# Will this change to a Trainium2 kernel pass its check?

The kernel runs 3 model parts in a row (tinystar, lstm, stablelm) on the 8 cores of one Trainium2 chip. It is written with Tile and Bass and kept as a source tree under src/, which a build step joins into one file. The check builds it, runs it in the instruction-level simulator with the race detector on, and compares the outputs with a reference. The source before the change passes.

## The change

~~~diff
--- a/src/tinystar/ffn.py
+++ b/src/tinystar/ffn.py
@@ -3,7 +3,7 @@
 from src.common.types import P, Act
 from src.common.warm import warm
 from src.tinystar.config import B_M, B_UP, BLOCKS, D, EPS, G_M, KT, PARTS, UT
-from src.tinystar.project import keep, normed, sums
+from src.tinystar.project import leave, normed, round_off
 UP_BANKS = (4, 5, 0, 1, 4, 5)
 def chain(s, out, lhs, weights, part, ready, start, stop):
     n = 6 * len(weights)
@@ -12,22 +12,31 @@
         s.arrived(s.pe, weights[k // 6])
         last = s.lanes.nc.tensor.matmul(out, lhsT=lhs[:, k, :], rhs=weights[k // 6][:, k % 6, part], start=start and k == 0, stop=stop and k == n - 1)
     return last
+def bank(arena, h):
+    return arena.bank(2 + h)[:, 0:PARTS[h].stop - PARTS[h].start]
 def own(s, arena, c, p, l, x, lhs, weights, row, h, ready=lambda k: None, stop=True):
-    nc, part, out = s.lanes.nc, PARTS[h], sums(arena)[h]
+    nc, part, out = s.lanes.nc, PARTS[h], bank(arena, h)
     for i, t in enumerate(x):
         nc.tensor.matmul(out, lhsT=c.ident[:], rhs=t[:, part], start=i == 0, stop=False)
     chain(s, out, lhs, weights, part, ready, False, False)
-    return s.pe.mark(nc.tensor.matmul(out, lhsT=c.ones[:, 0:P], rhs=p.rows[l][:, row + part.start:row + part.stop], start=False, stop=stop))
+    n = s.pe.mark(nc.tensor.matmul(out, lhsT=c.ones[:, 0:P], rhs=p.rows[l][:, row + part.start:row + part.stop], start=False, stop=stop))
+    s.done(s.pe, arena.pairs[1])
+    return n
 def residual(s, arena, p, ends, y=None):
     counts = []
-    for h, (part, n, ps) in enumerate(zip(PARTS, ends, sums(arena))):
-        lane = s.dve if y is None or h else s.act
-        lane.wait(s.pe, n)
+    for h, (part, n) in enumerate(zip(PARTS, ends)):
+        ps = bank(arena, h)
         if y is None:
-            counts.append((lane, lane.mark(s.lanes.nc.vector.bn_stats(p.st[:, h, :], ps))))
+            s.dve.wait(s.pe, n)
+            n = s.dve.mark(s.lanes.nc.vector.bn_stats(p.st[:, h, :], ps))
+            s.done(s.dve, arena.pairs[1])
+            moves.copy_after(s, s.act, p.x32[:, part], ps, (s.dve, n))
+            s.hand(s.act, p.x32)
+            s.done(s.act, arena.pairs[1])
         else:
-            counts.append((lane, moves.copy(s, lane, y[:, part], ps)))
-        s.done(lane, arena.pairs[1])
+            lane = s.dve if h else s.act
+            counts.append((lane, moves.copy_after(s, lane, y[:, part], ps, (s.pe, n))))
+            s.done(lane, arena.pairs[1])
     return counts
 def statistics(s, arena, c, p, rhs):
     awake = lambda n: warm(s, arena, 0, c.ident[:], rhs, n)
@@ -70,19 +79,20 @@
         statistics(s, arena, c, p, w_o[:, 0, 0:512])
         p.slots.free(s, w_o)
         stream.pump(s, loads[0])
-        s.done(s.pe, *x, p.mix, p.rows[l], c.ones, pairs[1], c.ident)
+        s.done(s.pe, *x, p.mix, p.rows[l], c.ones, c.ident)
     norm.power(lanes, c, p)
     ups, downs = ([p.slots.take() for _ in range(BLOCKS)] for _ in range(2))
     with Section(lanes, f"norm{l}") as s:
-        normed(s, arena, c, p, l, G_M, B_M, sums(arena))
+        normed(s, arena, c, p, l, G_M, B_M, p.x32)
         warm(s, arena, 0, c.ident[:], ups[0][:, 0, 0:512], 4)
         for lane in (s.dve, s.act):
             s.hand(lane, p.ht)
-        s.done(s.dve, p.mv, p.rstd, p.xn, p.vec[l], pairs[3])
+        s.done(s.dve, p.mv, p.rstd, p.xn, p.vec[l], p.x32, pairs[3])
         s.done(s.act, p.vec[l], pairs[3])
-        keep(s, arena, p)
+        round_off(s, p)
         s.done(s.pe, p.xn, c.ident, pairs[3], ups[0])
     exchange.to_peer(p.htx[l][:], p.ht[:])
+    leave(lanes, p)
     with Section(lanes, f"up{l}") as s:
         if beside:
             beside(s)
@@ -101,8 +111,9 @@
     with Section(lanes, f"down{l}") as s:
         own(s, arena, c, p, l, p.x, p.hid[:, 0], downs, D, 0, stop=False)
         warm(s, arena, 0, c.ident[:], downs[1][:, 0, 0:512], 4)
-        ends = [s.pe.mark(lanes.nc.tensor.matmul(arena.bank(2 + h)[:, 0:part.stop - part.start], lhsT=c.ident[:], rhs=p.partx[:, part], start=False,
-                                                 stop=True)) for h, part in enumerate(PARTS)]
+        ends = [s.pe.mark(lanes.nc.tensor.matmul(bank(arena, h), lhsT=c.ident[:], rhs=p.partx[:, part], start=False, stop=True))
+                for h, part in enumerate(PARTS)]
+        s.done(s.pe, pairs[1])
         counts = residual(s, arena, p, ends, y)
         if tail:
             tail(s, counts)
@@ -110,5 +121,5 @@
             statistics(s, arena, c, p, downs[1][:, 0, 0:512])
         p.slots.free(s, *downs)
         stream.pump(s, loads[2])
-        s.done(s.pe, p.hid, p.partx, *p.x, p.rows[l], pairs[1], c.ident, c.ones)
+        s.done(s.pe, p.hid, p.partx, *p.x, p.rows[l], c.ident, c.ones)
 
--- a/src/tinystar/layers.py
+++ b/src/tinystar/layers.py
@@ -5,6 +5,8 @@
     for l in range(LAYERS):
         project.run(lanes, arena, c, p, l)
         exchange.gather(p.kvall[l][:], p.kv[:])
+        if l:
+            project.leave(lanes, p)
         if l == 0:
             start.later(lanes, arena, c, p, gap)
         attend.run(lanes, arena, c, p, l, stream, (14, 16)[l])
--- a/src/tinystar/plan.py
+++ b/src/tinystar/plan.py
@@ -30,6 +30,7 @@
         self.inv = act.take("ts_inv", [P, 4], F32)
         self.quotient = act.take("ts_quotient", [P, 4, E], BF16)
         self.mix = act.take("ts_mix", [P, KT, P], BF16)
+        self.x32 = act.take("ts_x32", [P, D], F32)
         self.hid = act.take("ts_hid", [P, 2, UT, P], BF16)
         self.tokens = arena.region("act", skip=37 * 1024).take("ts_tokens", [P, D], BF16)
         const = arena.region("const", skip=2048)
--- a/src/tinystar/project.py
+++ b/src/tinystar/project.py
@@ -3,20 +3,15 @@
 from src.common.types import P, Act, Alu
 from src.common.warm import warm
 from src.tinystar.config import B_A, B_KV, B_Q, E, G_A, KT, PARTS, PER, ROWS, SCALE
-Q_BANKS = (4, 5, 1, 6, 7, 0)
-def sums(arena):
-    return [arena.bank(2 + h)[:, 0:part.stop - part.start] for h, part in enumerate(PARTS)]
-def keep(s, arena, p):
-    high, low = p.x
-    for part, ps in zip(PARTS, sums(arena)):
-        n = moves.copy_after(s, s.act, high[:, part], ps, (s.dve, s.dve.n))
-        s.dve.wait(s.act, n)
-        s.dve.mark(s.lanes.nc.vector.tensor_tensor(low[:, part], ps, high[:, part], Alu.subtract))
-    for lane in (s.act, s.dve):
-        s.done(lane, *p.x, arena.pairs[1])
+Q_BANKS = (4, 5, 1, 2, 3, 6)
+def round_off(s, p):
+    moves.copy(s, s.act, p.x[0][:], p.x32[:])
+    s.done(s.act, *p.x[:1], p.x32)
+def leave(lanes, p):
+    lanes.nc.gpsimd.tensor_tensor(p.x[1][:], p.x32[:], p.x[0][:], Alu.subtract)
 def normed(s, arena, c, p, l, gain, bias, x):
     vec = p.vec[l]
-    ready = max(norm.centre(s, p.xn[:, part], t, p) for part, t in zip(PARTS, x))
+    ready = max(norm.centre(s, p.xn[:, part], x[:, part], p) for part in PARTS)
     tiles = []
     for h, (lane, ks) in enumerate(((s.dve, range(4)), (s.act, range(4, KT)))):
         ps = arena.bank16(6 + h)
@@ -37,7 +32,6 @@
     s.dve.wait(s.pe, n)
     s.dve.mark(s.lanes.nc.vector.tensor_scalar(p.kv[:], out, p.vec[l][:, B_KV:B_KV + 1], None, Alu.add))
     s.hand(s.dve, p.kv)
-    s.give(0, s.dve)
     s.done(s.dve, arena.pairs[0])
     s.done(s.pe, p.wkv[l], arena.pairs[0])
 def queries(s, arena, p, l, w, tiles):
@@ -57,20 +51,21 @@
                 lane.mark(nc.scalar.activation(dst, src, Act.Identity, bias=bias, scale=SCALE))
             s.give(bank, lane)
             s.done(lane, arena.pairs[bank // 2])
-    s.done(s.pe, p.ht, *(arena.pairs[i] for i in (0, 2, 3)))
+    s.done(s.pe, p.ht, *arena.pairs)
     s.done(s.dve, p.qt, p.vec[l])
     s.done(s.act, p.qt, p.vec[l])
 def run(lanes, arena, c, p, l):
     norm.power(lanes, c, p)
     with Section(lanes, f"project{l}") as s:
-        tiles = normed(s, arena, c, p, l, G_A, B_A, sums(arena) if l else [p.tokens[:, part] for part in PARTS])
-        s.done(s.dve, p.mv, p.xn, *([] if l else [p.tokens]))
+        x = p.x32 if l else p.tokens
+        tiles = normed(s, arena, c, p, l, G_A, B_A, x)
+        s.done(s.dve, p.mv, p.xn, x)
         keys_values(s, arena, p, l, tiles)
         s.done(s.pe, p.xn, c.ident)
         w = p.slots.take()
         queries(s, arena, p, l, w, tiles)
         if l:
-            keep(s, arena, p)
+            round_off(s, p)
         s.claim(s.pe, 5)
         warm(s, arena, 5, c.ident[:], w[:, 0, 0:512], 10)
         p.slots.free(s, w)
~~~

## Review

The diff adds the tile p.x32 to plan.py, taken from the act region after p.mix and before p.hid, and hands it between sections. This look reads src/tinystar/plan.py around that hunk: at which offsets does the act region place its tiles, and does p.tokens with its fixed skip of 37 * 1024 lie beyond or inside the shifted tiles?

~~~text
$ cat -n src/tinystar/plan.py | sed -n '1,60p'
1	from src.common.stream import Slots
2	from src.common.types import BF16, F32, P
3	from src.tinystar.config import B_Q, D, E, G_M, GROUPS, JT, KT, LAYERS, UT, VECTORS
4	class Plan:
5	    def __init__(self, arena):
6	        act = arena.region("act")
7	        self.x = [act.take(f"ts_x{name}", [P, D], BF16) for name in ("h", "l")]
8	        self.kvall = [act.take("ts_kvall0", [P, 8, P], BF16)]
9	        wkv = [act.at]
10	        self.wkv = [act.take("ts_wkv0", [P, KT, P], BF16)]
11	        act = arena.region("act", skip=12 * 1024)
12	        self.kvall.append(act.take("ts_kvall1", [P, 8, P], BF16))
13	        wkv.append(act.at)
14	        self.wkv.append(act.take("ts_wkv1", [P, KT, P], BF16))
15	        self.xn = act.take("ts_xn", [P, D], BF16)
16	        self.ht = act.take("ts_ht", [P, KT, P], BF16)
17	        self.qt = act.take("ts_qt", [P, GROUPS, 512], BF16)
18	        self.kt = act.take("ts_kt", [P, JT, P], BF16)
19	        self.kv = act.take("ts_kv", [P, P], BF16)
20	        self.vrow = act.take("ts_vrow", [P, JT, P], BF16)
21	        self.vt = act.take("ts_vt", [P, JT, E + 2], BF16)
22	        self.st = act.take("ts_st", [P, 2, 6], F32)
23	        self.mv = act.take("ts_mv", [P, 2], F32)
24	        self.rstd = act.take("ts_rstd", [P, 1], F32)
25	        self.top = act.take("ts_top", [P, 12], BF16)
26	        pt = act.at
27	        self.pt = [act.take(f"ts_pt{i}", [P, 512], BF16) for i in range(4)]
28	        self.htx = [arena.place(f"ts_htx{l}", [P, KT, P], BF16, at) for l, at in enumerate(wkv)]
29	        self.part, self.partx = (arena.place(f"ts_{name}", [P, D], BF16, pt + at) for name, at in (("part", 0), ("partx", 2048)))
30	        self.inv = act.take("ts_inv", [P, 4], F32)
31	        self.quotient = act.take("ts_quotient", [P, 4, E], BF16)
32	        self.mix = act.take("ts_mix", [P, KT, P], BF16)
33	        self.hid = act.take("ts_hid", [P, 2, UT, P], BF16)
34	        self.tokens = arena.region("act", skip=37 * 1024).take("ts_tokens", [P, D], BF16)
35	        const = arena.region("const", skip=2048)
36	        self.mask = const.take("ts_mask", [P, 2 * P], BF16)
37	        late = arena.region("act", skip=43904)
38	        assert act.at <= late.at
39	        self.maskt = late.take("ts_maskt", [P, 2, P], BF16)
40	        self.rows = [const.take(f"ts_rows{l}", [P, 2 * D], BF16) for l in range(LAYERS)]
41	        self.vrows = [const.take(f"ts_vrows{l}", [VECTORS - B_Q, P], BF16) for l in range(LAYERS)]
42	        self.vec16 = [const.take(f"ts_vec16{l}", [P, G_M], BF16) for l in range(LAYERS)]
43	        self.other16 = [const.take(f"ts_other16{l}", [P, B_Q - G_M], BF16) for l in range(LAYERS)]
44	        self.vec = [const.take(f"ts_vec{l}", [P, VECTORS], F32) for l in range(LAYERS)]
45	        ring = arena.region("ring")
46	        self.slots = Slots([ring.take(f"ts_w{i}", [P, 6, D], BF16) for i in range(7)])
~~~

The lines show p.x, p.kvall[0] and p.wkv[0] placed from the start of the act region, the tiles from p.kvall[1] on from an offset of 12 * 1024, p.tokens fixed at 37 * 1024, and an assertion that act.at stays at or below the late region at 43904; they do not yet show which tile p.tokens covers, since D, GROUPS, JT, E and UT are unknown. The import in plan.py points to src/tinystar/config.py: what are all the values there?

~~~text
$ grep -rnE = src/tinystar/config.py
1:LAYERS = 2
2:TOKENS, D, HEADS, E, FFN = 1024, 768, 12, 64, 3072
3:KT = D // 128
4:UT = FFN // 2 // 128
5:BLOCKS = UT // KT
6:EPS = 1e-5
7:SCALE = 0.125
8:NEG = -1e30
9:JT = 8
10:PARTS = (slice(0, 512), slice(512, D))
11:GROUPS, PER = 3, 4
12:ROWS = 32
13:G_A, B_A, G_M, B_M, B_UP, B_Q, B_KV = 0, 6, 12, 18, 24, 36, 48
14:VECTORS = 49
~~~

With D 768, KT 6, UT 12, GROUPS 3, JT 8 and E 64, the tile sizes from 12288 on put p.x32 at about 33668 to 36740 and p.hid at 36740 to 42884 before any rounding of addresses. That stays clear of p.tokens at 37888 for p.x32, and below 43904. Following arena.region in plan.py: which other lines of src/ place tiles in the act region, or use p.tokens?

~~~text
$ grep -rnE 'region\(|arena\.place\(|skip=|\.tokens|maskt|def bank|def bank16|\.pairs\b|def take|def place' src
src/duet.py:55:    def taken(self, half):
src/duet.py:79:        tokens, store = lambda: self.outputs.tokens(self.exchange, ls), self.outputs
src/tinystar/start.py:25:    moves.copy_after(s, s.act, p.maskt[:].rearrange("p j n -> p (j n)"), ps, (s.pe, n))
src/tinystar/start.py:27:    s.done(s.act, p.maskt, arena.pairs[3])
src/tinystar/start.py:28:    s.done(s.pe, arena.pairs[3])
src/tinystar/start.py:31:    gap = arena.region("act", skip=36 * 1024).take("gap", [P, 2 * P], F32)
src/tinystar/start.py:41:        norm.stats(s, [p.tokens[:, part] for part in PARTS], p, EPS)
src/tinystar/start.py:42:        s.done(s.dve, p.tokens)
src/tinystar/start.py:44:        s.done(s.pe, arena.pairs[2], c.ident)
src/tinystar/start.py:45:        s.done(s.dve, arena.pairs[2])
src/tinystar/start.py:59:        s.done(s.pe, arena.pairs[2], c.ident)
src/tinystar/start.py:60:        s.done(s.dve, arena.pairs[2])
src/tinystar/project.py:16:        s.done(lane, *p.x, arena.pairs[1])
src/tinystar/project.py:41:    s.done(s.dve, arena.pairs[0])
src/tinystar/project.py:42:    s.done(s.pe, p.wkv[l], arena.pairs[0])
src/tinystar/project.py:59:            s.done(lane, arena.pairs[bank // 2])
src/tinystar/project.py:60:    s.done(s.pe, p.ht, *(arena.pairs[i] for i in (0, 2, 3)))
src/tinystar/project.py:66:        tiles = normed(s, arena, c, p, l, G_A, B_A, sums(arena) if l else [p.tokens[:, part] for part in PARTS])
src/tinystar/project.py:67:        s.done(s.dve, p.mv, p.xn, *([] if l else [p.tokens]))
src/tinystar/plan.py:6:        act = arena.region("act")
src/tinystar/plan.py:11:        act = arena.region("act", skip=12 * 1024)
src/tinystar/plan.py:28:        self.htx = [arena.place(f"ts_htx{l}", [P, KT, P], BF16, at) for l, at in enumerate(wkv)]
src/tinystar/plan.py:29:        self.part, self.partx = (arena.place(f"ts_{name}", [P, D], BF16, pt + at) for name, at in (("part", 0), ("partx", 2048)))
src/tinystar/plan.py:34:        self.tokens = arena.region("act", skip=37 * 1024).take("ts_tokens", [P, D], BF16)
src/tinystar/plan.py:35:        const = arena.region("const", skip=2048)
src/tinystar/plan.py:37:        late = arena.region("act", skip=43904)
src/tinystar/plan.py:39:        self.maskt = late.take("ts_maskt", [P, 2, P], BF16)
src/tinystar/plan.py:45:        ring = arena.region("ring")
src/tinystar/ffn.py:30:        s.done(lane, arena.pairs[1])
src/tinystar/ffn.py:64:    pairs = arena.pairs
src/tinystar/ffn.py:68:        x = p.x if l else [p.tokens]
src/tinystar/attend.py:75:        mask = p.maskt[:, unit[0] % 2:unit[0] % 2 + len(unit), :]
src/tinystar/attend.py:124:        s, p, (b01, b23, b45, b67) = self.s, self.p, self.arena.pairs
src/tinystar/attend.py:125:        s.done(s.pe, p.qt, p.kt, p.kvall[self.l], p.vrow, p.vt, p.top, p.mask, p.maskt, p.quotient, self.c.ident, *p.pt, b01, b23, b45, b67)
src/tinystar/load.py:7:    return s.load(lane, p.tokens[:], view.rearrange("i c d -> i (c d)"), p.tokens)
src/common/warm.py:7:        s.done(s.pe, arena.pairs[bank // 2])
src/common/arena.py:15:    def take(self, name, shape, dtype):
src/common/arena.py:22:        return self.arena.place(name, shape, dtype, at)
src/common/arena.py:28:        self.pairs = [nc.alloc_psum_tensor(f"banks{2 * i}{2 * i + 1}", [P, 1024], F32) for i in range(4)]
src/common/arena.py:29:    def place(self, name, shape, dtype, at):
(107 lines in all)
~~~

The printed part shows start.py line 31 placing gap at 36 * 1024 and load.py line 7 loading p.tokens; the listing was cut at 40 of 107 lines, so it does not show every user. The diff orders p.x32 through s.hand and s.done, and the sections order the banks through s.done, s.claim and s.give: in which file and on which lines are those defined, together with the copies in moves and the arena banks?

~~~text
$ grep -rnE 'def (hand|done|claim|give|mark|wait|arrived|copy|copy_after|centre|stats|power|warm|bank|bank16|to_peer|gather|__enter__|__exit__)\b' src
src/duet.py:22:    def warm(self, n):
src/tinystar/attend.py:16:    def claim(self, *banks):
src/common/norm.py:3:def stats(s, chunks, p, eps):
src/common/norm.py:14:def power(lanes, c, p):
src/common/norm.py:16:def centre(s, out, x, p):
src/common/warm.py:1:def warm(s, arena, bank, lhs, rhs, n):
src/common/moves.py:9:def copy(s, lane, out, in_):
src/common/moves.py:12:def copy_after(s, lane, out, in_, *counts):
src/common/arena.py:34:    def bank(self, i, n=1):
src/common/arena.py:37:    def bank16(self, i, n=1):
src/common/order.py:4:    def mark(self, inst, by=1):
src/common/order.py:8:    def wait(self, other, n):
src/common/order.py:36:    def __enter__(self):
src/common/order.py:42:    def done(self, lane, *tensors):
src/common/order.py:45:    def hand(self, lane, *tensors, skip=0):
src/common/order.py:52:    def give(self, what, lane, n=None):
src/common/order.py:54:    def claim(self, lane, *what):
src/common/order.py:58:    def arrived(self, lane, tensor):
src/common/order.py:67:    def __exit__(self, *args):
src/common/exchange.py:9:    def __enter__(self):
src/common/exchange.py:12:    def __exit__(self, *args):
src/common/exchange.py:16:    def gather(self, every, mine, pattern="R p f -> S p R f", hold=False):
src/common/exchange.py:21:    def to_peer(self, other, mine):
~~~

The grep places mark, wait, done, hand, give, claim, arrived and the exit of a section in src/common/order.py, lines 4 to 67, and the copies in src/common/moves.py lines 9 and 12. This look reads order.py: what does done give up for a tensor, and what happens to a claim without a give?

~~~text
$ cat -n src/common/order.py | sed -n '1,80p'
1	class Lane:
2	    def __init__(self, engine, sem):
3	        self.engine, self.sem, self.n, self.seen = engine, sem, 0, {}
4	    def mark(self, inst, by=1):
5	        inst.then_inc(self.sem, by)
6	        self.n += by
7	        return self.n
8	    def wait(self, other, n):
9	        if n > self.seen.get(other, 0):
10	            self.engine.wait_ge(other.sem, n)
11	            self.seen[other] = n
12	    def wait_self(self):
13	        self.wait(self, self.n)
14	class Lanes:
15	    def __init__(self, tc, dmas):
16	        nc = tc.nc
17	        self.tc, self.nc = tc, nc
18	        self.spare = [tc.alloc_semaphore(f"dma{i}") for i in range(dmas)]
19	        self.pe = Lane(nc.tensor, tc.alloc_semaphore("lane_pe"))
20	        self.act = Lane(nc.scalar, tc.alloc_semaphore("lane_act"))
21	        self.dve = Lane(nc.vector, tc.alloc_semaphore("lane_dve"))
22	        self.pool = Lane(nc.gpsimd, tc.alloc_semaphore("lane_pool"))
23	        self.sp = Lane(nc.sync, None)
24	        self.dmas = []
25	    def dma(self):
26	        lane = Lane(None, self.spare.pop(0))
27	        self.dmas.append(lane)
28	        return lane
29	class Section:
30	    def __init__(self, lanes, name):
31	        self.lanes, self.name, self.keys, self.credits, self.arrivals = lanes, name, {}, {}, {}
32	        self.ends, self.hands, self.banks = {}, [], {}
33	        self.pe, self.act, self.dve, self.pool, self.sp = lanes.pe, lanes.act, lanes.dve, lanes.pool, lanes.sp
34	    def _all(self):
35	        return [self.pe, self.act, self.dve, self.pool, self.sp, *self.lanes.dmas]
36	    def __enter__(self):
37	        for lane in self._all():
38	            lane.n, lane.seen = 0, {}
39	        self.guard = self.lanes.tc.tile_critical(name=self.name, done=self.keys)
40	        self.guard.__enter__()
41	        return self
42	    def done(self, lane, *tensors):
43	        self.banks.update({(lane, t.name): (lane.n, t) for t in tensors if t.name.startswith("banks")})
44	        self.ends.setdefault(lane, {}).update((t.name, t) for t in tensors if not t.name.startswith("banks"))
45	    def hand(self, lane, *tensors, skip=0):
46	        self.hands.append((lane, lane.n + skip, tensors))
47	    def alone(self, c, lane, *tensors):
48	        self.hand(lane, *tensors)
49	        lane.mark(lane.engine.copy(c.spark[:], c.minus_half[:]) if lane is self.act else lane.engine.engine_nop())
50	    def early(self, lane, *tensors):
51	        lane.engine.clobber_nop([lane.engine.lower_ap(t[:]) for t in tensors])
52	    def give(self, what, lane, n=None):
53	        self.credits.setdefault(what, []).append((lane, lane.n if n is None else n))
54	    def claim(self, lane, *what):
55	        for one in what:
56	            for other, n in self.credits.pop(one, ()):
57	                lane.wait(other, n)
58	    def arrived(self, lane, tensor):
59	        for dma, n in self.arrivals.get(tensor.name, ()):
60	            lane.wait(dma, n)
61	    def load(self, lane, out, in_, *tensors, engine=None, run=None):
62	        cap = {"max_dma_last_dim": run} if run else {}
63	        n = lane.mark((engine or self.lanes.nc.sync).dma_start(out=out, in_=in_, **cap), 16)
64	        if tensors:
65	            self.done(lane, *tensors)
66	        return n
67	    def __exit__(self, *args):
68	        if args[0] is None:
69	            for (lane, _), (n, bank) in self.banks.items():
70	                self.keys.setdefault((lane.sem, n), []).append(bank[:])
71	            for lane, n, tensors in self.hands:
72	                self.keys.setdefault((lane.sem, min(n, lane.n)), []).extend(t[:] for t in tensors)
73	            for lane in self._all():
74	                if lane.n:
75	                    self.keys.setdefault((lane.sem, lane.n), []).extend(t[:] for t in self.ends.get(lane, {}).values())
76	        return self.guard.__exit__(*args)
~~~

order.py lines 42 to 46 and 67 to 76 show that done on a bank pair records the count at that moment, done on another tensor records the final count of the lane, and hand records the count at the hand; a claim without a give waits for nothing. The new Q_BANKS and the dropped give(0) in project.py depend on that. Which reads gave banks 2, 3 and 6, and which lane empties each bank?

~~~text
$ cat -n src/tinystar/project.py | sed -n '6,78p'
6	Q_BANKS = (4, 5, 1, 6, 7, 0)
7	def sums(arena):
8	    return [arena.bank(2 + h)[:, 0:part.stop - part.start] for h, part in enumerate(PARTS)]
9	def keep(s, arena, p):
10	    high, low = p.x
11	    for part, ps in zip(PARTS, sums(arena)):
12	        n = moves.copy_after(s, s.act, high[:, part], ps, (s.dve, s.dve.n))
13	        s.dve.wait(s.act, n)
14	        s.dve.mark(s.lanes.nc.vector.tensor_tensor(low[:, part], ps, high[:, part], Alu.subtract))
15	    for lane in (s.act, s.dve):
16	        s.done(lane, *p.x, arena.pairs[1])
17	def normed(s, arena, c, p, l, gain, bias, x):
18	    vec = p.vec[l]
19	    ready = max(norm.centre(s, p.xn[:, part], t, p) for part, t in zip(PARTS, x))
20	    tiles = []
21	    for h, (lane, ks) in enumerate(((s.dve, range(4)), (s.act, range(4, KT)))):
22	        ps = arena.bank16(6 + h)
23	        n = norm.turn(s, c, 6 + h, ps, [p.xn[:, k::KT] for k in ks], ready)
24	        lane.wait(s.pe, n)
25	        for i, k in enumerate(ks):
26	            out = norm.scale(s, lane, p.ht[:, k, :], ps[:, i * P:(i + 1) * P], vec[:, gain + k:gain + k + 1], vec[:, bias + k:bias + k + 1])
27	            tiles.append((lane, out))
28	    return tiles
29	def chain(s, out, weights, p, tiles):
30	    for k in range(KT):
31	        s.pe.wait(*tiles[k])
32	        last = s.lanes.nc.tensor.matmul(out, lhsT=weights(k), rhs=p.ht[:, k, :], start=k == 0, stop=k == KT - 1)
33	    return s.pe.mark(last)
34	def keys_values(s, arena, p, l, tiles):
35	    out = arena.bank(0)[:, 0:P]
36	    n = chain(s, out, lambda k: p.wkv[l][:, k, :], p, tiles)
37	    s.dve.wait(s.pe, n)
38	    s.dve.mark(s.lanes.nc.vector.tensor_scalar(p.kv[:], out, p.vec[l][:, B_KV:B_KV + 1], None, Alu.add))
39	    s.hand(s.dve, p.kv)
40	    s.give(0, s.dve)
41	    s.done(s.dve, arena.pairs[0])
42	    s.done(s.pe, p.wkv[l], arena.pairs[0])
43	def queries(s, arena, p, l, w, tiles):
44	    nc = s.lanes.nc
45	    for n, bank in enumerate(Q_BANKS):
46	        out = arena.bank(bank)[:, 0:P]
47	        s.claim(s.pe, bank)
48	        ready = chain(s, out, lambda k: w[:, k, n * P:(n + 1) * P], p, tiles)
49	        for half, lane in enumerate((s.act, s.dve)):
50	            h, rows = 2 * n + half, slice(half * E, (half + 1) * E)
51	            dst = p.qt[0:E, h // PER, :].rearrange("p (m h i) -> p m h i", h=PER, i=ROWS)[:, :, h % PER, :]
52	            src, bias = out[rows].rearrange("p (m i) -> p m i", i=ROWS), p.vec[l][rows, B_Q + h:B_Q + h + 1]
53	            lane.wait(s.pe, ready)
54	            if half:
55	                lane.mark(nc.vector.tensor_scalar(dst, src, SCALE, bias, Alu.mult, Alu.add))
56	            else:
57	                lane.mark(nc.scalar.activation(dst, src, Act.Identity, bias=bias, scale=SCALE))
58	            s.give(bank, lane)
59	            s.done(lane, arena.pairs[bank // 2])
60	    s.done(s.pe, p.ht, *(arena.pairs[i] for i in (0, 2, 3)))
61	    s.done(s.dve, p.qt, p.vec[l])
62	    s.done(s.act, p.qt, p.vec[l])
63	def run(lanes, arena, c, p, l):
64	    norm.power(lanes, c, p)
65	    with Section(lanes, f"project{l}") as s:
66	        tiles = normed(s, arena, c, p, l, G_A, B_A, sums(arena) if l else [p.tokens[:, part] for part in PARTS])
67	        s.done(s.dve, p.mv, p.xn, *([] if l else [p.tokens]))
68	        keys_values(s, arena, p, l, tiles)
69	        s.done(s.pe, p.xn, c.ident)
70	        w = p.slots.take()
71	        queries(s, arena, p, l, w, tiles)
72	        if l:
73	            keep(s, arena, p)
74	        s.claim(s.pe, 5)
75	        warm(s, arena, 5, c.ident[:], w[:, 0, 0:512], 10)
76	        p.slots.free(s, w)
77	        c.table(s, Act.Exp)
78	        s.done(s.dve, p.ht, p.rstd)
~~~

Lines 48 to 59 of project.py show s.act and s.dve each reading half of every bank, with a give and a done per bank, and lines 31 and 36 show the key and value matmuls already waiting for all turned tiles; nothing in these lines gives banks 2, 3 or 6 before queries. In the diff p.x32 is written in residual and read in ffn.py: in which order do own, residual, statistics, norm and down run there?

~~~text
$ cat -n src/tinystar/ffn.py | sed -n '32,111p'
32	def statistics(s, arena, c, p, rhs):
33	    awake = lambda n: warm(s, arena, 0, c.ident[:], rhs, n)
34	    awake(6)
35	    s.pe.wait(s.dve, s.dve.n)
36	    awake(4)
37	    norm.finish_stats(s, p, EPS)
38	    s.pe.wait(s.dve, s.dve.n)
39	    awake(3)
40	def up(s, arena, p, l, weights, side, counts):
41	    nc, ht = s.lanes.nc, (p.ht, p.htx[l])[side]
42	    for g, bank in enumerate(UP_BANKS[3 * side:3 * side + 3]):
43	        if side and g:
44	            s.pe.wait(s.act, counts[0, 4 * g - 1])
45	        for t in range(4 * g, 4 * g + 4):
46	            i, w = t % 4, weights[t // 6][:, :, t % 6::6]
47	            for k in range(KT):
48	                last = nc.tensor.matmul(arena.bank(bank)[:, i * P:(i + 1) * P], lhsT=w[:, k, :], rhs=ht[:, k, :], start=k == 0, stop=k == KT - 1)
49	        n = s.pe.mark(last)
50	        if side and g:
51	            p.slots.free(s, weights[g - 1])
52	        s.act.wait(s.pe, n)
53	        for t in range(4 * g, 4 * g + 4):
54	            i = t % 4
55	            counts[side, t] = s.act.mark(nc.scalar.activation(p.hid[:, side, t, :], arena.bank(bank)[:, i * P:(i + 1) * P], Act.Gelu_apprx_tanh,
56	                                                              bias=p.vec[l][:, B_UP + t:B_UP + t + 1]))
57	def others(s, arena, p, weights, counts):
58	    for h, (cols, lane) in enumerate(zip(PARTS, (s.act, s.dve))):
59	        out = arena.bank(6 + h)[:, 0:cols.stop - cols.start]
60	        n = s.pe.mark(chain(s, out, p.hid[:, 1], weights, cols, lambda k: s.pe.wait(s.act, counts[1, k]), True, True))
61	        moves.copy_after(s, lane, p.part[:, cols], out, (s.pe, n))
62	        s.hand(lane, p.part)
63	def run(lanes, arena, c, p, l, stream, exchange, loads, y=None, tail=None, beside=None):
64	    pairs = arena.pairs
65	    with Section(lanes, f"out{l}") as s:
66	        c.table(s, Act.Gelu_apprx_tanh)
67	        w_o = p.slots.take()
68	        x = p.x if l else [p.tokens]
69	        residual(s, arena, p, [own(s, arena, c, p, l, x, p.mix, [w_o], 0, h) for h in range(2)])
70	        statistics(s, arena, c, p, w_o[:, 0, 0:512])
71	        p.slots.free(s, w_o)
72	        stream.pump(s, loads[0])
73	        s.done(s.pe, *x, p.mix, p.rows[l], c.ones, pairs[1], c.ident)
74	    norm.power(lanes, c, p)
75	    ups, downs = ([p.slots.take() for _ in range(BLOCKS)] for _ in range(2))
76	    with Section(lanes, f"norm{l}") as s:
77	        normed(s, arena, c, p, l, G_M, B_M, sums(arena))
78	        warm(s, arena, 0, c.ident[:], ups[0][:, 0, 0:512], 4)
79	        for lane in (s.dve, s.act):
80	            s.hand(lane, p.ht)
81	        s.done(s.dve, p.mv, p.rstd, p.xn, p.vec[l], pairs[3])
82	        s.done(s.act, p.vec[l], pairs[3])
83	        keep(s, arena, p)
84	        s.done(s.pe, p.xn, c.ident, pairs[3], ups[0])
85	    exchange.to_peer(p.htx[l][:], p.ht[:])
86	    with Section(lanes, f"up{l}") as s:
87	        if beside:
88	            beside(s)
89	        counts = {}
90	        up(s, arena, p, l, ups, 0, counts)
91	        own(s, arena, c, p, l, p.x, p.hid[:, 0], downs, D, 1, lambda k: s.pe.wait(s.act, counts[0, k]), False)
92	        warm(s, arena, 2, c.ident[:], ups[0][:, 0, 0:512], 3)
93	        up(s, arena, p, l, ups, 1, counts)
94	        s.hand(s.act, p.hid)
95	        others(s, arena, p, downs, counts)
96	        s.done(s.pe, p.ht, p.htx[l], *downs, p.hid, *p.x, p.rows[l], c.ones, c.ident, *pairs)
97	        s.done(s.act, p.vec[l], pairs[0], pairs[2], pairs[3])
98	        s.done(s.dve, pairs[3])
99	        stream.pump(s, loads[1])
100	    exchange.to_peer(p.partx[:], p.part[:])
101	    with Section(lanes, f"down{l}") as s:
102	        own(s, arena, c, p, l, p.x, p.hid[:, 0], downs, D, 0, stop=False)
103	        warm(s, arena, 0, c.ident[:], downs[1][:, 0, 0:512], 4)
104	        ends = [s.pe.mark(lanes.nc.tensor.matmul(arena.bank(2 + h)[:, 0:part.stop - part.start], lhsT=c.ident[:], rhs=p.partx[:, part], start=False,
105	                                                 stop=True)) for h, part in enumerate(PARTS)]
106	        counts = residual(s, arena, p, ends, y)
107	        if tail:
108	            tail(s, counts)
109	        else:
110	            statistics(s, arena, c, p, downs[1][:, 0, 0:512])
111	        p.slots.free(s, *downs)
~~~

ffn.py lines 65 to 84 run own, residual, statistics, then the norm section, and lines 86 to 96 read p.x in own. In the branch without y, the new residual hands p.x32 on s.act after each half, so __exit__ files the same tile under two counts of one semaphore. The diff also puts leave outside any section. In lib/concourse, where is the done argument of tile_critical turned into waits?

~~~text
$ grep -rnE 'def tile_critical|done\b.*(dict|None|items|keys)|critical.*done|done.*critical' lib/concourse
(library or docs, not printed)
~~~

The grep points to lib/concourse/tile_rust.pyi, lines 849 and 854 for tile_critical with its done dictionary, and line 1127 for the boundary instructions. This look reads from line 845: does an access listed under two counts of one semaphore end at the larger count or at the first, and do later instructions outside a section, such as leave, wait for it?

~~~text
$ cat -n lib/concourse/tile_rust.pyi | sed -n '845,924p'
(library or docs, not printed)
~~~

The stub lines of tile_rust.pyi give the signature of tile_critical and say nothing on duplicate counts or on instructions outside a section, so that question stays open. The next place for it is the documentation of the done dictionary: which lines in docs/ tell when a tensor listed under a semaphore and a count is released?

~~~text
$ grep -rnE 'done=|done dict|tile_critical.*(wait|release|access|key|listed|tensor)|names? .* count.*(semaphore|release)' docs
(library or docs, not printed)
~~~

The grep settles the duplicate counts: lines 140 to 149 of docs/trainium-docs/programming-models/02-tile.md say a tile under several keys counts as finished only when every key is reached, so both hands of p.x32 count. Does the page settle whether leave and the sections are ordered both ways?

~~~text
$ cat -n docs/trainium-docs/programming-models/02-tile.md | sed -n '133,172p'
(library or docs, not printed)
~~~

The page answers for sections with done=: by lines 143 to 154, an instruction of the body is held until earlier work on what it accesses is finished, and later code with a dependency on a listed tile's use in the body is held until that tile's value is reached. Still open from the diff are the rounding of addresses by arena.take, other placements in the act region beside the shifted p.hid, and the gpsimd queue around leave. Which lines of src/ set or use these?

~~~text
$ grep -rnE 'region\("|nc\.gpsimd|self\.at\b|mark\(.*copy|\.place\(|def region|s\.pool\b' src
src/tinystar/layers.py:13:            lanes.nc.gpsimd.memset(p.qt[E:E + 1, :, :], 0.0)
src/tinystar/start.py:9:        nc.gpsimd.iota(gap[ROWS * g:ROWS * (g + 1), :], [[-128, 2], [-1, 8], [-8, 16]], base=0, channel_multiplier=8,
src/tinystar/start.py:31:    gap = arena.region("act", skip=36 * 1024).take("gap", [P, 2 * P], F32)
src/tinystar/plan.py:6:        act = arena.region("act")
src/tinystar/plan.py:11:        act = arena.region("act", skip=12 * 1024)
src/tinystar/plan.py:28:        self.htx = [arena.place(f"ts_htx{l}", [P, KT, P], BF16, at) for l, at in enumerate(wkv)]
src/tinystar/plan.py:29:        self.part, self.partx = (arena.place(f"ts_{name}", [P, D], BF16, pt + at) for name, at in (("part", 0), ("partx", 2048)))
src/tinystar/plan.py:34:        self.tokens = arena.region("act", skip=37 * 1024).take("ts_tokens", [P, D], BF16)
src/tinystar/plan.py:35:        const = arena.region("const", skip=2048)
src/tinystar/plan.py:37:        late = arena.region("act", skip=43904)
src/tinystar/plan.py:45:        ring = arena.region("ring")
src/tinystar/load.py:38:    s.dve.mark(nc.vector.tensor_copy(p.vec[l][:, 0:G_M], p.vec16[l][:]))
src/tinystar/load.py:41:    s.dve.mark(nc.vector.tensor_copy(p.vec[l][:, B_KV:B_KV + 1], ps[:, HEADS:n]))
src/tinystar/load.py:44:    s.dve.mark(s.lanes.nc.vector.tensor_copy(p.vec[l][:, G_M:B_Q], p.other16[l][:]))
src/common/norm.py:15:    lanes.nc.gpsimd.tensor_tensor(p.rstd[:], p.rstd[:], c.minus_half[:], Alu.pow)
src/common/moves.py:11:    return lane.mark((nc.scalar.copy if lane is s.act else nc.vector.tensor_copy)(out, in_))
src/common/arena.py:14:        self.arena, self.name, self.at, self.end = arena, name, start, start + size
src/common/arena.py:19:        at = self.at
src/common/arena.py:20:        self.at += -(-size // 32) * 32
src/common/arena.py:21:        assert self.at <= self.end, f"{name} ends {self.at - self.end} bytes behind region {self.name}"
src/common/arena.py:22:        return self.arena.place(name, shape, dtype, at)
src/common/arena.py:31:    def region(self, name, skip=0):
src/common/order.py:22:        self.pool = Lane(nc.gpsimd, tc.alloc_semaphore("lane_pool"))
src/common/order.py:33:        self.pe, self.act, self.dve, self.pool, self.sp = lanes.pe, lanes.act, lanes.dve, lanes.pool, lanes.sp
src/common/order.py:49:        lane.mark(lane.engine.copy(c.spark[:], c.minus_half[:]) if lane is self.act else lane.engine.engine_nop())
src/common/consts.py:7:        region = arena.region("const")
src/common/consts.py:19:            s.pool.mark(nc.gpsimd.iota(count[:], [[1, 8]], base=0, channel_multiplier=0, allow_small_or_imprecise_dtypes=True))
src/common/consts.py:20:            n = s.pool.mark(nc.gpsimd.memset(ident32[:], 0.0))
src/common/consts.py:21:            s.pool.wait(s.pool, n)
src/common/consts.py:22:            made = s.pool.mark(nc.gpsimd.affine_select(ident32[:], ident32[:], [[-1, P]], Alu.not_equal, 1.0, base=0, channel_multiplier=1))
src/common/consts.py:29:            s.dve.wait(s.pool, made)
src/common/consts.py:30:            s.dve.mark(nc.vector.tensor_copy(self.ident[:], ident32[:]))
src/common/consts.py:31:            s.done(s.pool, count, ident32)
src/lstm/project.py:9:        lane.mark((s.lanes.nc.scalar.copy if lane is s.act else s.lanes.nc.vector.tensor_copy)(out, src))
src/lstm/plan.py:8:        early = arena.region("act", skip=3072)
src/lstm/plan.py:10:        act = arena.region("act", skip=12 * 1024)
src/lstm/plan.py:14:        self.xown = arena.place("ls_xown", [P, STEPS, SEQS], BF16, h0t)
src/lstm/plan.py:15:        act = arena.region("act", skip=36 * 1024)
src/lstm/plan.py:23:        self.y0 = arena.region("act", skip=46080).take("y0", [P, FT * P], BF16)
src/lstm/plan.py:24:        const = arena.region("const", skip=11 * 1024)
(62 lines in all)
~~~

The grep answers the rounding: arena.py line 20 rounds to 32 bytes, so p.x32 lies at 33760 to 36832 and p.hid at 36832 to 42976, below 43904. It shows src/lstm/plan.py lines 8 to 15 calling arena.region on the act region at 3072, 12 * 1024 and 36 * 1024, without the lifetimes of their tiles. The bodies of exchange.py were not shown.

## Verdict

1. The change copies the residual sum from PSUM to p.x32, rounds it on s.act, computes the low half on gpsimd in leave, and lets queries use banks 2 and 3.
2. Memory: plan.py lines 11 to 34 and the 32-byte rounding in arena.py line 20 put p.x32 at 33760 to 36832, before gap at 36864 and p.tokens at 37888. p.hid ends at 42976, so the assertion at 43904 holds.
3. p.x32: __exit__ in order.py files both hands, and on the Tile page a tile listed under more than one key counts as finished once each of them is reached. The reads in norm and project1 are listed by done. For these listed tiles the page orders leave, as ordinary code, behind the section before it, and the accesses of a later section behind leave.
4. Banks 2 and 3: own, residual and queries record done after their accesses. The s.act copy waits for bn_stats, which waits for the matmul. On the Tile page, an instruction in a body with done= is held back by earlier work on what it accesses. No give of bank 6 is shown before the one in queries, but s.pe waits for all tiles in keys_values, which runs before queries.
5. Bank 0 leaves Q_BANKS, so its dropped give has no claim in queries.
6. Queue: leave waits for s.act counts that precede it; no printed line makes those wait for leave. The bodies of exchange.py stay open.
7. The heaviest open risk is the shifted p.hid against src/lstm/plan.py tiles from 36 * 1024, with lifetimes unread. A pass is likely.

Forecast: passes.

## The check

~~~text
tile_stack_tinystar_lstm_stablelm.py: 35 modules, 1703 lines
Relative error of output 0 in the simulator: 4.566e-03
Relative error of output 1 in the simulator: 4.888e-03
Relative error of output 2 in the simulator: 5.971e-03
1 passed
~~~

## What the pass rests on

The check confirmed the pass: the outputs match within about 6e-03. The wait given to moves.copy_after in residual is the candidate for the guard of the read of banks 2 and 3, and the printed lines did not show the body of copy_after. This look reads src/common/moves.py: which waits does copy_after issue, and would moves.copy issue any?

~~~text
$ cat -n src/common/moves.py | sed -n '1,20p'
1	from src.common.types import P
2	def turn(s, c, out, tiles, rows=slice(0, P)):
3	    n, at = rows.stop - rows.start, 0
4	    for t in tiles:
5	        cols = t.shape[-1]
6	        last = s.lanes.nc.tensor.transpose(out[0:cols, at:at + n], t, c.ident[rows, rows])
7	        at += n
8	    return s.pe.mark(last)
9	def copy(s, lane, out, in_):
10	    nc = s.lanes.nc
11	    return lane.mark((nc.scalar.copy if lane is s.act else nc.vector.tensor_copy)(out, in_))
12	def copy_after(s, lane, out, in_, *counts):
13	    for other, n in counts:
14	        lane.wait(other, n)
15	    return copy(s, lane, out, in_)
~~~

The diff shows residual as it now stands: bn_stats on s.dve, then the s.act copy to p.x32 after the count n. This look reads lines 12 to 45 of the changed src/tinystar/ffn.py: does anything else in residual or in own make s.act wait for the matmuls into banks 2 and 3 before the copy?

~~~text
$ cat -n src/tinystar/ffn.py | sed -n '12,45p'
12	        s.arrived(s.pe, weights[k // 6])
13	        last = s.lanes.nc.tensor.matmul(out, lhsT=lhs[:, k, :], rhs=weights[k // 6][:, k % 6, part], start=start and k == 0, stop=stop and k == n - 1)
14	    return last
15	def bank(arena, h):
16	    return arena.bank(2 + h)[:, 0:PARTS[h].stop - PARTS[h].start]
17	def own(s, arena, c, p, l, x, lhs, weights, row, h, ready=lambda k: None, stop=True):
18	    nc, part, out = s.lanes.nc, PARTS[h], bank(arena, h)
19	    for i, t in enumerate(x):
20	        nc.tensor.matmul(out, lhsT=c.ident[:], rhs=t[:, part], start=i == 0, stop=False)
21	    chain(s, out, lhs, weights, part, ready, False, False)
22	    n = s.pe.mark(nc.tensor.matmul(out, lhsT=c.ones[:, 0:P], rhs=p.rows[l][:, row + part.start:row + part.stop], start=False, stop=stop))
23	    s.done(s.pe, arena.pairs[1])
24	    return n
25	def residual(s, arena, p, ends, y=None):
26	    counts = []
27	    for h, (part, n) in enumerate(zip(PARTS, ends)):
28	        ps = bank(arena, h)
29	        if y is None:
30	            s.dve.wait(s.pe, n)
31	            n = s.dve.mark(s.lanes.nc.vector.bn_stats(p.st[:, h, :], ps))
32	            s.done(s.dve, arena.pairs[1])
33	            moves.copy_after(s, s.act, p.x32[:, part], ps, (s.dve, n))
34	            s.hand(s.act, p.x32)
35	            s.done(s.act, arena.pairs[1])
36	        else:
37	            lane = s.dve if h else s.act
38	            counts.append((lane, moves.copy_after(s, lane, y[:, part], ps, (s.pe, n))))
39	            s.done(lane, arena.pairs[1])
40	    return counts
41	def statistics(s, arena, c, p, rhs):
42	    awake = lambda n: warm(s, arena, 0, c.ident[:], rhs, n)
43	    awake(6)
44	    s.pe.wait(s.dve, s.dve.n)
45	    awake(4)
~~~

moves.py lines 9 to 15 show that copy issues no wait and copy_after waits for each count given. In ffn.py lines 25 to 35 the one wait on s.act in the branch without y is the count n of s.dve at line 33. Taking just that wait away asks whether it alone orders the copy behind the matmuls of own.

In src/tinystar/ffn.py line 33, the s.act copy from banks 2 and 3 into p.x32 waits for the bn_stats count on s.dve, and bn_stats waits at line 30 for the s.pe count of the last matmul. Inside a section Tile adds no waits between instructions of the body, so this is the order of the PSUM read behind the accumulation. With moves.copy in its place, s.act can read the bank while s.pe still writes it, and nothing in the printed lines orders the two accesses.

~~~diff
--- a/src/tinystar/ffn.py
+++ b/src/tinystar/ffn.py
@@ -30,7 +30,7 @@
             s.dve.wait(s.pe, n)
             n = s.dve.mark(s.lanes.nc.vector.bn_stats(p.st[:, h, :], ps))
             s.done(s.dve, arena.pairs[1])
-            moves.copy_after(s, s.act, p.x32[:, part], ps, (s.dve, n))
+            moves.copy(s, s.act, p.x32[:, part], ps)
             s.hand(s.act, p.x32)
             s.done(s.act, arena.pairs[1])
         else:
~~~

A data race: the race detector likely reports the s.act copy at line 33 of src/tinystar/ffn.py against a matmul of own on bank 2 or 3, in section out0.

~~~text
tile_stack_tinystar_lstm_stablelm.py: 35 modules, 1703 lines
E   concourse.bass_interp.WorkerRaceCondition: Worker process crashed during simulation: 1 (exit code 1), 2 (exit code 1), 3 (exit code 1), 4 (exit code 1), 5 (exit code 1), 6 (exit code 1), 7 (exit code 1), 8 (exit code 1)
E   Worker 1 raised bass_rust.PsumBankConflict: PSUM bank conflict (core 0): Activation READ(banks23) and the earlier PE WRITE(banks23) both use PSUM bank 2, partitions 0-31, and nothing orders them: the earlier instruction is PE instruction #241 and engine Activation is only synchronized with PE instructions through #238. Two engines may not access one 2048-byte PSUM bank within the same 32-partition quadrant at the same time, reads included and whether or not their bytes overlap (here partitions 0-127 on PE and 0-127 on Activation): the bank is one single-ported RAM per partition and the hardware does not arbitrate. On trn2 the NEFF runs to completion and NRT reports TRAINIUM_NC_ERROR_TYPE_PSUM_COLLISION (NRT_EXEC_COMPLETED_WITH_ERR, code 1004), a colliding read can return corrupted data and a colliding Activation or DVE write is mostly dropped; measured for every pairing of a PE write, an Activation read or write and a DVE read or write in one block, clean across quadrants and across banks. Order the two with a semaphore wait, or put them on different banks. (neuron-cc's scheduler
E   Prior Instruction I-910 :  PE Matmult wait:S[dma2]>=96 out=[dt.float32@banks23_set:[[1024, 128], [1, 512]]] in=[dt.bfloat16@timed_kernel/ts_w1_138_set:[[4608, 128], [1, 512]], dt.bfloat16@timed_kernel/ts_mix_121_set:[[768, 128], [1, 128]]] start_tensor_calc=False stop_tensor_calc=False tile_size=(128, 128) tile_position=(0, 0)  layer=timed_kernel
E   Current Instruction I-927 : ACT TensorCopy wait:S[dma10]>=16 out=[dt.float32@timed_kernel/ts_x32_122_set:[[768, 128], [1, 512]]] in=[dt.float32@banks23_set:[[1024, 128], [1, 512]]]  update:S[lane_act]++1 layer=timed_kernel
E   Prior WRITE AP: PhysicalAccessPattern(ap=[[1024, 128], [1, 512]], offset=0, dtype=dt.float32, dynamic_ap_info=None, memref='banks23', memsetref='banks23_set', shape_register=None, bass_ap=None)
E   Current READ AP: PhysicalAccessPattern(ap=[[1024, 128], [1, 512]], offset=0, dtype=dt.float32, dynamic_ap_info=None, memref='banks23', memsetref='banks23_set', shape_register=None, bass_ap=None)
E   Prior Instruction Traceback:
E     File "test_sim_stack_tinystar_lstm_stablelm.py", line 1161, in test_tile_stack_tinystar_lstm_stablelm
E       _rtest()
E     File "test_sim_stack_tinystar_lstm_stablelm.py", line 867, in test_tile_stack_tinystar_lstm_stablelm
E       _ret = tile_stack_tinystar_lstm_stablelm_kernel(tc, ins, outs)
E     File "src/main.py:10, in tile_stack_tinystar_lstm_stablelm_kernel
E       schedule__run(tc, ins, outs)
E     File "src/schedule.py:51, in schedule__run
E       tinystar_layers__run(lanes, arena, c, ts, stream, exchange, ins, vectors, ls.y0, hand_over, keys)
E     File "src/tinystar/layers.py:17, in tinystar_layers__run
E       tinystar_ffn__run(lanes, arena, c, p, l, stream, exchange, (1, 1, 0))
E     File "src/tinystar/ffn.py:78, in tinystar_ffn__run
E       tinystar_ffn__residual(s, arena, p, [tinystar_ffn__own(s, arena, c, p, l, x, p.mix, [w_o], 0, h) for h in range(2)])
E     File "src/tinystar/ffn.py:21, in tinystar_ffn__own
E       tinystar_ffn__chain(s, out, lhs, weights, part, ready, False, False)
E     File "src/tinystar/ffn.py:13, in tinystar_ffn__chain
E       last = s.lanes.nc.tensor.matmul(out, lhsT=lhs[:, k, :], rhs=weights[k // 6][:, k % 6, part], start=start and k == 0, stop=stop and k == n - 1)
E   Current Instruction Traceback:
E     File "test_sim_stack_tinystar_lstm_stablelm.py", line 1161, in test_tile_stack_tinystar_lstm_stablelm
E       _rtest()
E     File "test_sim_stack_tinystar_lstm_stablelm.py", line 867, in test_tile_stack_tinystar_lstm_stablelm
E       _ret = tile_stack_tinystar_lstm_stablelm_kernel(tc, ins, outs)
E     File "src/main.py:10, in tile_stack_tinystar_lstm_stablelm_kernel
E       schedule__run(tc, ins, outs)
E     File "src/schedule.py:51, in schedule__run
E       tinystar_layers__run(lanes, arena, c, ts, stream, exchange, ins, vectors, ls.y0, hand_over, keys)
E     File "src/tinystar/layers.py:17, in tinystar_layers__run
E       tinystar_ffn__run(lanes, arena, c, p, l, stream, exchange, (1, 1, 0))
E     File "src/tinystar/ffn.py:78, in tinystar_ffn__run
E       tinystar_ffn__residual(s, arena, p, [tinystar_ffn__own(s, arena, c, p, l, x, p.mix, [w_o], 0, h) for h in range(2)])
E     File "src/tinystar/ffn.py:33, in tinystar_ffn__residual
E       common_moves__copy(s, s.act, p.x32[:, part], ps)
E     File "src/common/moves.py:11, in common_moves__copy
E       return lane.mark((nc.scalar.copy if lane is s.act else nc.vector.tensor_copy)(out, in_))
E   (The other workers' errors are in this exception's `raised`, and on stderr.)
1 failed
~~~

## Why

In the branch without y of residual in src/tinystar/ffn.py, bn_stats on s.dve waits for the s.pe count of its half's last matmul, and the s.act copy from banks 2 and 3 into p.x32 waits for the bn_stats count. With moves.copy in place of copy_after that wait was gone and the check failed: worker 1 raised PsumBankConflict between the s.act read at line 33 and an earlier PE matmul of own in bank 2. That run isolates this wait; no run isolates the placement of p.x32, leave or the new Q_BANKS.

In the source before the change and in the changed version, both passing, each read of banks 2 and 3 in residual followed the matmuls by a count, direct or through s.dve; the run whose s.act copy was given no count failed.

Read before the verdict: src/tinystar/plan.py:1-60, src/common/order.py:1-80, src/tinystar/project.py:6-78, src/tinystar/ffn.py:32-111, lib/concourse/tile_rust.pyi:845-924, docs/trainium-docs/programming-models/02-tile.md:133-172.
